# Will this change to a Trainium2 kernel pass its check?

The kernel runs 3 model parts in a row (switch, bloom560, glmedge) on the 8 cores of one Trainium2 chip. It is written with Tile and Bass and kept as a source tree under src/, which a build step joins into one file. The check builds it, runs it in the instruction-level simulator with the race detector on, and compares the outputs with a reference. The source before the change passes.

## The change

~~~diff
--- a/src/bloom560/attention.py
+++ b/src/bloom560/attention.py
@@ -1,8 +1,9 @@
 from src.bloom560.qkv import K, Q, TURNED, V, Projection
-from src.common.softmax import Units
+from src.common.softmax import WIDE, Units
 class Attention(Units):
     units = [(h, i, 128 * i + 128) for c in range(2) for h in range(2) for i in range(4 * c, 4 * c + 4)]
     on_dve = (1, 3, 5, 7, 9, 11, 13)
+    columns = WIDE
     def __init__(self, k, projections):
         super().__init__(k)
         a, self.projections = k.a, projections
--- a/src/bloom560/sections.py
+++ b/src/bloom560/sections.py
@@ -41,7 +41,7 @@
         k, "bloom_mlp",
         pe="ps zeros ones brow2 ident y0b got2 wo2 z3 h3t hid2 y1b " + " ".join(f"wd2_{i}" for i in range(8)),
         act="ps zeros mv2 shift2 z3 h3t gm2f bm2f hid2 cols r3",
-        dve="st2 mv2 shift2 z3 h3t gm2f bm2f junk3 r3 strip3 own3 g3 g3f w3u",
+        dve="st2 mv2 shift2 z3 h3t gm2f bm2f junk3 r3 strip3 g3 g3f w3u",
     ):
         gain = glm_load.load_gain(k)
         touch(k, pe="wo2 wu2_0 wu2_1 wu2_3 wu2_4 wu2_5 wu2_6 wd2_0 wd2_1", act="hid2", dve="z3 h3t")
@@ -53,6 +53,7 @@
         loaded = glm_load.load_gate_up(k) | {"g": gain}
         ready = outproj.norm(k, ticks)
         glm_front.own_rows(k)
+        finished(k, k.dve, "own3")
         gelu = mlp.up(k, ready)
         finished(k, k.pe, *(f"wu2_{i}" for i in range(8)))
         k.pe.wait(nc.sync, k.pe.n)
--- a/src/common/softmax.py
+++ b/src/common/softmax.py
@@ -1,9 +1,11 @@
 from src.common.arena import BF
 from src.common.kernel import ACTF, ALU, chain
-TAKEN, OWN, SUM = (slice(0, 128), slice(2, 130)), (slice(0, 64), slice(63, 127)), (64, 127)
+NARROW = ((slice(0, 65), slice(0, 64), 64), (slice(65, 130), slice(0, 64), 64))
+WIDE = ((slice(0, 128), slice(0, 64), 64), (slice(2, 130), slice(63, 127), 127))
 class Units:
     key = v = s = p = pt = nat = negm = rec = back = None
     units = on_dve = ()
+    columns = NARROW
     def __init__(self, k):
         self.k, self.t = k, {}
     def score(self, u):
@@ -51,14 +53,15 @@
         counter.wait(nc.tensor, tick)
         if u % 4 == 0 and u >= 8:
             k.dve.wait(nc.tensor, self.t["sent", u // 4 - 2])
-        out, v = k.a.bank(6 + u // 4 % 2)[:, 128 * (u % 4) : 128 * (u % 4) + 128], self.v[:].rearrange("p j h e -> p j (h e)")
-        self.t["mix", u] = k.pe(chain(nc, out, ((self.pt[:, u % 2, 128 * j : 128 * j + 128], v[:, j, TAKEN[head]]) for j in range(n // 128))))
+        taken = self.columns[head][0]
+        out, v = k.a.bank(6 + u // 4 % 2)[:, 128 * (u % 4) :][:, 0 : taken.stop - taken.start], self.v[:].rearrange("p j h e -> p j (h e)")
+        self.t["mix", u] = k.pe(chain(nc, out, ((self.pt[:, u % 2, 128 * j : 128 * j + 128], v[:, j, taken]) for j in range(n // 128))))
     def normalize(self, g):
-        k, v, head = self.k, self.k.nc.vector, self.units[4 * g][0]
+        k, v, (_, own, total) = self.k, self.k.nc.vector, self.columns[self.units[4 * g][0]]
         out = k.a.bank(6 + g % 2).rearrange("p (u e) -> p u e", u=4)
         k.pe.wait(v, self.t["mix", 4 * g + 3])
-        k.dve.wait(v, k.dve(v.reciprocal(self.rec[:, 0:4], out[:, :, SUM[head]])))
-        self.t["nat", g] = k.dve(v.tensor_tensor(self.nat[:], out[:, :, OWN[head]], self.rec[:, 0:4].unsqueeze(2).broadcast_to([128, 4, 64]), op=ALU.mult))
+        k.dve.wait(v, k.dve(v.reciprocal(self.rec[:, 0:4], out[:, :, total])))
+        self.t["nat", g] = k.dve(v.tensor_tensor(self.nat[:], out[:, :, own], self.rec[:, 0:4].unsqueeze(2).broadcast_to([128, 4, 64]), op=ALU.mult))
     def send(self, g):
         k, nc = self.k, self.k.nc
         k.dve.wait(nc.tensor, self.t["nat", g])
--- a/src/glmedge/sections.py
+++ b/src/glmedge/sections.py
@@ -10,7 +10,7 @@
     ):
         k.nc.scalar.preload_act_table_set("silu_and_others")
         touch(k, pe="w3g wd3 own3 y1b", act="gate3 part3", dve="x4 hid3")
-        warm(k, 3, 12)
+        warm(k, 3, 10)
         mlp.turn(k)
         warm(k, 3, 3)
         mlp.down(k, mlp.gate_up(k))
--- a/src/schedule.py
+++ b/src/schedule.py
@@ -25,10 +25,10 @@
         on_rank0(k, lambda: store_y0(range(4)))
         exchange(k, [(a.x4n[:], a.z4[1:32:2, :])], repeat="R j f -> S (R j) f")
         store_y1 = rows_to_rank0(k, a.y1b, a.y1all, k.outs[1])
-        on_rank0(k, lambda: store_y1(range(2)))
+        on_rank0(k, lambda: store_y1(range(3)))
         glm.feed(k)
         exchange(k, [(a.parts3[:], a.part3[:])], rearrange="R (S j) f -> S (R j) f", sizes=dict(j=16))
         glm.finish(k)
-        on_rank0(k, lambda: store_y1(range(2, 4)))
+        on_rank0(k, lambda: store_y1(range(3, 4)))
         blocks_to_rank0(k, a.y2b, a.y2all, k.outs[2])
 
--- a/src/switch/sections.py
+++ b/src/switch/sections.py
@@ -44,12 +44,11 @@
             front.square(k, got_x, i, last)
         nc.vector.wait_ge(*got_c)
         gain = k.dve(nc.vector.tensor_copy(a.ga1f[:], a.ga1[:]))
+        folded = qkv.fold_gain(k, got_w, gain, (0, 1))
         r0, terms = front.rstd(k, 0, last)
         k.pool.wait(nc.tensor, filled)
-        warm(k, 3, 6)
+        warm(k, 3, 8)
         rb = front.rows(k, 0, terms)
-        warm(k, 3, 5)
-        folded = qkv.fold_gain(k, got_w, gain, (0, 1))
         for i in (4, 5):
             front.square(k, got_x, i, last)
         k.pool.wait(nc.vector, zeros)
~~~

## Review

The diff changes the column choice in src/common/softmax.py from TAKEN, OWN and SUM to a class attribute with NARROW as the default. This read is to find out how Units uses these columns, which semaphores order mix, normalize and send, and which defaults a subclass would inherit.

~~~text
$ cat -n src/common/softmax.py | sed -n '1,80p'
1	from src.common.arena import BF
2	from src.common.kernel import ACTF, ALU, chain
3	TAKEN, OWN, SUM = (slice(0, 128), slice(2, 130)), (slice(0, 64), slice(63, 127)), (64, 127)
4	class Units:
5	    key = v = s = p = pt = nat = negm = rec = back = None
6	    units = on_dve = ()
7	    def __init__(self, k):
8	        self.k, self.t = k, {}
9	    def score(self, u):
10	        k, nc, (head, tile, n) = self.k, self.k.nc, self.units[u]
11	        if u >= 2:
12	            k.dve.wait(nc.tensor, self.t["max", u - 2])
13	        out = k.a.bank(2 * (u % 2), 2)
14	        for x in range(0, n, 512):
15	            last = nc.tensor.matmul(out[:, x : min(n, x + 512)], self.q(head, tile), self.key[:, x : min(n, x + 512)], start=True, stop=True)
16	        self.t["score", u] = k.pe(last)
17	    def maximum(self, u):
18	        k, v, (head, tile, n) = self.k, self.k.nc.vector, self.units[u]
19	        k.pe.wait(v, self.t["score", u])
20	        if u >= 2:
21	            k.act.wait(v, self.t["exp", u - 2])
22	        self.t["max", u] = k.dve(v.tensor_tensor_reduce(
23	            out=self.s[:, u % 2, 0:n], in0=k.a.bank(2 * (u % 2), 2)[:, 0:n], in1=self.bias(head, tile, n), scale=-1.0, scalar=3.0e38,
24	            op0=ALU.add, op1=ALU.min, accum_out=self.negm[:, u : u + 1],
25	        ))
26	    def exp(self, u):
27	        k, s, n = self.k, self.k.nc.scalar, self.units[u][2]
28	        k.dve.wait(s, self.t["max", u])
29	        if u >= 2:
30	            k.pe.wait(s, self.t["turn", u - 2])
31	        self.t["exp", u] = k.act(s.activation(self.p[:, u % 2, 0:n], self.s[:, u % 2, 0:n], ACTF.Exp, bias=self.negm[:, u : u + 1], scale=-1.0))
32	    def turn(self, u):
33	        k, nc, n = self.k, self.k.nc, self.units[u][2]
34	        k.act.wait(nc.tensor, self.t["exp", u])
35	        if u >= 2:
36	            counter, tick = self.t["copy", u - 2]
37	            counter.wait(nc.tensor, tick)
38	        for j in range(n // 128):
39	            last = nc.tensor.transpose(k.a.bank(4 + u % 2, dtype=BF)[:, 128 * j : 128 * j + 128], self.weights(self.p[:, u % 2, :], j), k.a.ident[:])
40	        self.t["turn", u] = k.pe(last)
41	    def copy(self, u):
42	        k, nc, n = self.k, self.k.nc, self.units[u][2]
43	        eng, c, copy = (nc.vector, k.dve, nc.vector.tensor_copy) if u in self.on_dve else (nc.scalar, k.act, nc.scalar.copy)
44	        k.pe.wait(eng, self.t["turn", u])
45	        if u >= 2:
46	            k.pe.wait(eng, self.t["mix", u - 2])
47	        self.t["copy", u] = c, c(copy(self.pt[:, u % 2, 0:n], k.a.bank(4 + u % 2, dtype=BF)[:, 0:n]))
48	    def mix(self, u):
49	        k, nc, (head, _, n) = self.k, self.k.nc, self.units[u]
50	        counter, tick = self.t["copy", u]
51	        counter.wait(nc.tensor, tick)
52	        if u % 4 == 0 and u >= 8:
53	            k.dve.wait(nc.tensor, self.t["sent", u // 4 - 2])
54	        out, v = k.a.bank(6 + u // 4 % 2)[:, 128 * (u % 4) : 128 * (u % 4) + 128], self.v[:].rearrange("p j h e -> p j (h e)")
55	        self.t["mix", u] = k.pe(chain(nc, out, ((self.pt[:, u % 2, 128 * j : 128 * j + 128], v[:, j, TAKEN[head]]) for j in range(n // 128))))
56	    def normalize(self, g):
57	        k, v, head = self.k, self.k.nc.vector, self.units[4 * g][0]
58	        out = k.a.bank(6 + g % 2).rearrange("p (u e) -> p u e", u=4)
59	        k.pe.wait(v, self.t["mix", 4 * g + 3])
60	        k.dve.wait(v, k.dve(v.reciprocal(self.rec[:, 0:4], out[:, :, SUM[head]])))
61	        self.t["nat", g] = k.dve(v.tensor_tensor(self.nat[:], out[:, :, OWN[head]], self.rec[:, 0:4].unsqueeze(2).broadcast_to([128, 4, 64]), op=ALU.mult))
62	    def send(self, g):
63	        k, nc = self.k, self.k.nc
64	        k.dve.wait(nc.tensor, self.t["nat", g])
65	        turned = k.a.bank(6 + g % 2, dtype=BF)[0:64, 0:512]
66	        for u in range(4):
67	            last = nc.tensor.transpose(turned[:, 128 * u : 128 * u + 128], self.nat[:, u, :], self.back[:])
68	        k.pe.wait(nc.vector, k.pe(last))
69	        out, in_ = self.sent(g, turned)
70	        self.t["sent", g] = k.dve(nc.vector.tensor_copy(out, in_))
71	    def run(self, beside=None):
72	        n = len(self.units)
73	        for step in range(n + 5):
74	            if step < n:
75	                self.score(step)
76	                self.maximum(step)
77	            if 1 <= step <= n:
78	                self.exp(step - 1)
79	            if 2 <= step <= n + 1:
80	                self.turn(step - 2)
~~~

Lines 53-64 show column choice is indexed by head only, and the waits on mix, nat and sent are by tick. The diff puts columns = WIDE only in bloom560/attention.py. This grep is to find which classes derive from Units, and where softmax names, fold_gain, own3, finished, rows_to_rank0 and warm occur.

~~~text
$ grep -rnE 'Units|TAKEN|fold_gain|own3|def finished|def rows_to_rank0|def on_rank0|def warm|def touch|y1all' src
src/bloom560/sections.py:44:        dve="st2 mv2 shift2 z3 h3t gm2f bm2f junk3 r3 strip3 own3 g3 g3f w3u",
src/bloom560/attention.py:2:from src.common.softmax import Units
src/bloom560/attention.py:3:class Attention(Units):
src/switch/sections.py:52:        folded = qkv.fold_gain(k, got_w, gain, (0, 1))
src/switch/sections.py:69:        folded_v = qkv.fold_gain(k, got_w, gain, (2,))
src/switch/attention.py:2:from src.common.softmax import Units
src/switch/attention.py:3:class Attention(Units):
src/switch/qkv.py:12:def fold_gain(k, got, gain, mats):
src/schedule.py:27:        store_y1 = rows_to_rank0(k, a.y1b, a.y1all, k.outs[1])
src/common/warm.py:2:def warm(k, bank, n):
src/common/warm.py:6:def touch(k, pe="", act="", dve="", bank=7):
src/common/order.py:16:def finished(k, counter, *names):
src/common/exchange.py:16:def on_rank0(k, work):
src/common/exchange.py:33:def rows_to_rank0(k, tile, every, out):
src/common/softmax.py:3:TAKEN, OWN, SUM = (slice(0, 128), slice(2, 130)), (slice(0, 64), slice(63, 127)), (64, 127)
src/common/softmax.py:4:class Units:
src/common/softmax.py:55:        self.t["mix", u] = k.pe(chain(nc, out, ((self.pt[:, u % 2, 128 * j : 128 * j + 128], v[:, j, TAKEN[head]]) for j in range(n // 128))))
src/glmedge/sections.py:7:        pe="ps w3g w3u x4n x4 own3 y1b hid3 wd3 zeros ident",
src/glmedge/sections.py:12:        touch(k, pe="w3g wd3 own3 y1b", act="gate3 part3", dve="x4 hid3")
src/glmedge/mlp.py:50:        last = nc.tensor.matmul(a.bank(BANKS[n]), a.own3[0:32, :], a.y1b[0:32, 512 * (n % 2) : 512 * (n % 2) + 512], start=True, stop=False)
src/glmedge/front.py:12:    return k.dve(k.nc.vector.tensor_copy(k.a.own3[:], k.a.strip3[:, bass.ds(112 - k.pid * 16, 128)]))
src/glmedge/plan.py:7:    **stack(WU2 + 24_576, ("y2all", [2048], BF), ("y1all", [8, 1024], BF), ("y2b", [2048], BF)),
src/glmedge/plan.py:12:        ("own3", [128], BF), ("r3", [2], F32), ("g3", [2, 8], BF), ("g3f", [2, 8], F32),
~~~

The grep showed two subclasses of Units, one in src/switch/attention.py, which takes NARROW unless it sets columns itself, and two places where glmedge uses own3 on PE: the touch in glmedge/sections.py line 12 and glmedge/mlp.py line 50. This read is to find the units, key, v and head order in switch attention and whether it sets any columns of its own.

~~~text
$ cat -n src/switch/attention.py | sed -n '1,40p'
1	import concourse.bass as bass
2	from src.common.softmax import Units
3	class Attention(Units):
4	    units = [(0, i, 1024) for i in range(8)] + [(1, i, 1024) for i in range(4)]
5	    on_dve = (1, 3, 5, 7, 9)
6	    def __init__(self, k, values):
7	        super().__init__(k)
8	        a, self.values = k.a, values
9	        self.key, self.v = a.k1, a.v1
10	        self.s, self.p, self.pt, self.nat, self.negm, self.rec, self.back = a.s1, a.p1, a.pt1, a.nat1, a.negm1, a.rec1, a.flip
11	    def mix(self, u):
12	        self.k.act.wait(self.k.nc.tensor, self.values)
13	        super().mix(u)
14	    def q(self, head, tile):
15	        return (self.k.a.qb1 if head else self.k.a.qa1)[:, 128 * tile : 128 * tile + 128]
16	    def bias(self, head, tile, n):
17	        table, at = (self.k.a.bias_b, 128 * (3 - tile)) if head else (self.k.a.bias_a, 128 * (7 - tile))
18	        return table[:, at : at + n]
19	    def weights(self, p, j):
20	        return p[:, 512 * (j // 4) + j % 4 : 512 * (j // 4) + 512 : 4]
21	    def sent(self, g, turned):
22	        mix = self.k.a.mix1
23	        out = mix[0:64, :, 64 * g : 64 * g + 64] if g < 2 else mix[64:128, :, bass.ds(self.k.half * 64, 64)]
24	        return out.rearrange("p s (b j) -> p b s j", b=2), turned.rearrange("p (b s j) -> p b s j", b=2, s=8)
25	def attention(k, ready, values, bias):
26	    for counter, tick in ready:
27	        counter.wait(k.nc.tensor, tick)
28	    for ticket in bias:
29	        k.nc.vector.wait_ge(*ticket)
30	    Attention(k, values).run()
~~~

The earlier grep placed rows_to_rank0 and on_rank0 in src/common/exchange.py, whose row ranges the schedule hunk alters from range(2) to range(3). This read is to find which rows of y1all each store waits for, on what queue, and what semaphore counts it.

~~~text
$ cat -n src/common/exchange.py | sed -n '1,60p'
1	from concourse import mybir
2	from concourse.replica_groups import get_cc_xor_peer_info
3	from src.common.arena import BF
4	from src.common.kernel import CORES
5	def exchange(k, parts, **pattern):
6	    with k.tc.collective(replica_groups=CORES, shared_outs=[out for out, _ in parts], sems=len(parts) + 1) as cc:
7	        for (out, in_), sem in zip(parts, cc.sems):
8	            inc = cc.remote_dma_broadcast_einops(out, in_, remote_sem=sem, local_sem=cc.sems[-1], **pattern)
9	            cc.wait_inc(sem, inc, acquire=[out])
10	            cc.wait_inc(cc.sems[-1], k.nc.gpsimd.remote_dma_broadcast_local_sem_inc, acquire_for_writing=[in_], block_collective=True)
11	def gather_halves(k, halves):
12	    (one, first), (two, second) = halves
13	    pair = k.nc.dram_tensor("gathered", [128, *two.shape[1:]], BF, addr_space="Shared")[:, :, :]
14	    exchange(k, [(one, first), (pair, second)], repeat="R p f -> S p R f")
15	    k.nc.sync.dma_start(out=two, in_=pair)
16	def on_rank0(k, work):
17	    for arm in k.tc.SwitchCoreId([mybir.EngineType.SP], n=128):
18	        if arm.logical % 8 == 0:
19	            work()
20	def to_rank0(k, part, every, place):
21	    tc = k.tc
22	    with tc.collective(replica_groups=CORES, shared_outs=[every], sems=1, stream=part.tensor.name) as cc:
23	        for arm in tc.SwitchCoreId([mybir.EngineType.Pool], n=128):
24	            rank = arm.logical % 8
25	            if rank:
26	                peer = get_cc_xor_peer_info(arm.logical, rank, node_id_4=arm.node_id_4)
27	                route = dict(pid=peer.peer_pid, routing_id=peer.peer_routing_id, dma_engine_mask=peer.peer_dma_mask)
28	                cc.remote_dma(place(rank), part, remote_sem=cc.sems[0], **route)
29	                continue
30	            cc.wait_entry_barrier(synchronizes=[])
31	            masks = [get_cc_xor_peer_info(arm.logical ^ r, r, node_id_4=arm.node_id_4).peer_dma_mask for r in range(1, 8)]
32	            cc.wait_inc(cc.sems[0], sum(mask.bit_count() for mask in masks), acquire=[every])
33	def rows_to_rank0(k, tile, every, out):
34	    sync, n = k.nc.sync, tile.shape[1]
35	    through_hbm = every is None
36	    every = k.nc.dram_tensor(f"{tile.display_name}_all", [8, 128, n], BF) if through_hbm else every
37	    rows = out[:, :].rearrange("(b r j) f -> b j r f", b=4, r=8)
38	    sync.dma_start(out=rows[:, :, 0, :], in_=tile[:])
39	    def store(blocks):
40	        for b in blocks:
41	            part = every[1:, 32 * b : 32 * b + 32, :].rearrange("r j f -> j r f") if through_hbm else every[32 * b : 32 * b + 32, 1:, :]
42	            sync.dma_start(out=rows[b, :, 1:, :], in_=part)
43	    to_rank0(k, tile[:], every[:, :, :], (lambda rank: every[rank, :, :]) if through_hbm else (lambda rank: every[:, rank, :]))
44	    return store
45	def blocks_to_rank0(k, tile, every, out):
46	    k.nc.sync.dma_start(out=out[0:16, :], in_=tile[0:16, :])
47	    to_rank0(k, tile[0:16, :], every[:, :], lambda rank: every[16 * rank : 16 * rank + 16, :])
48	    on_rank0(k, lambda: k.nc.sync.dma_start(out=out[16:, :], in_=every[16:, :]))
~~~

Switch attention sets no columns, so it takes NARROW, and lines 9-10 name v1 and nat1. exchange.py lines 32-43 show stores per block of 32 rows on SP, reading every after acquire. The earlier grep found fold_gain at qkv.py line 12. Which engines, waits and tiles does it use, and how is v1 laid out?

~~~text
$ cat -n src/switch/qkv.py | sed -n '1,75p'
1	import concourse.bass as bass
2	from src.common.kernel import ACTF, ALU, chain
3	from src.switch.config import KT
4	def natural(half):
5	    return half.rearrange("p (i t q) -> p t q i", i=4, q=32)
6	def tiles(half, back=False):
7	    x = half.rearrange("p (t u) -> p t u", t=4)
8	    return (x[:, :, ::-1] if back else x).rearrange("p t (q i) -> p t q i", i=4)
9	def load_w(k, names):
10	    a, ins = k.a, k.ins
11	    return {m: k.stream.load(a.w_raw, a.w_raw[:, m, :, :], ins[f"switch_w_{'qkv'[m]}"][:, :].rearrange("(p k) c -> p k c", p=128)) for m in names}
12	def fold_gain(k, got, gain, mats):
13	    nc, a, v, s = k.nc, k.a, k.nc.vector, k.nc.scalar
14	    for eng in (v, s):
15	        for m in mats:
16	            eng.wait_ge(*got[m])
17	        k.dve.wait(eng, gain)
18	    for t in range(KT):
19	        g = a.ga1f[:, t : t + 1]
20	        m = slice(mats[0], mats[-1] + 1)
21	        last_v = v.tensor_scalar_mul(a.w_qkv[:, t, m, 0:64], a.w_raw[:, m, t, bass.ds(k.half * 128, 64)], g)
22	        last_s = s.activation(a.w_qkv[:, t, m, 64:128], a.w_raw[:, m, t, 64:128], ACTF.Copy, scale=g)
23	    return k.dve(last_v), k.act(last_s)
24	def project(k, m, n, ready, folded):
25	    nc, a = k.nc, k.a
26	    for i in range(4 * n, 4 * n + 4):
27	        ready[i][0].wait(nc.tensor, ready[i][1])
28	    k.dve.wait(nc.tensor, folded[0])
29	    k.act.wait(nc.tensor, folded[1])
30	    return k.pe(chain(nc, a.bank(2 * m + n), ((a.w_qkv[:, t, m, :], a.h1t[:, t, 512 * n : 512 * n + 512]) for t in range(KT))))
31	def scale(k, m, n, projected):
32	    a, v, cols, bank = k.a, k.nc.vector, slice(512 * n, 512 * n + 512), k.a.bank(2 * m + n)
33	    k.pe.wait(v, projected)
34	    if m:
35	        return k.dve(v.tensor_tensor(tiles(a.k1[:, cols]), natural(bank), natural(a.rb1[:, cols]), op=ALU.mult))
36	    out = tiles(a.qa1[0:64, cols], back=True)
37	    return k.dve(v.scalar_tensor_tensor(out, natural(bank[0:64, :]), 0.125, natural(a.rb1[0:64, cols]), op0=ALU.mult, op1=ALU.mult))
38	def query_b(k):
39	    a, v = k.a, k.nc.vector
40	    q, rb = a.ps[64:128, bass.ds(k.half * 512, 512)], a.rb1[64:128, bass.ds(k.half * 512, 512)]
41	    return k.dve(v.scalar_tensor_tensor(tiles(a.qb1[64:128, :], back=True), natural(q), 0.125, natural(rb), op0=ALU.mult, op1=ALU.mult))
42	def project_v(k, n, folded, r1, ones, free):
43	    nc, a, pe, s = k.nc, k.a, k.pe, k.nc.scalar
44	    k.dve.wait(nc.tensor, folded[0])
45	    k.act.wait(nc.tensor, folded[1])
46	    free[0].wait(nc.tensor, free[1])
47	    out = a.bank(6 + n)
48	    for i in range(4):
49	        tok = slice(512 * n + 128 * i, 512 * n + 128 * i + 128)
50	        last = chain(nc, out[:, 128 * i : 128 * i + 128], ((a.h1t[:, t, tok], a.w_qkv[:, t, 2, :]) for t in range(KT)))
51	    pe.wait(s, pe(last))
52	    k.pool.wait(s, ones)
53	    k.act.wait(s, r1)
54	    for i in range(4):
55	        last = s.activation(a.v1[:, 4 * n + i, :, 0:64], out[:, 128 * i : 128 * i + 128].rearrange("p (h e) -> p h e", h=2), ACTF.Copy, scale=a.r1[:, 4 * n + i : 4 * n + i + 1])
56	    return k.act(last)
~~~

The diff moves fold_gain ahead of front.rstd in src/switch/sections.py and changes the warm counts. This read is to find what stands around that place: got_w, got_c, zeros and filled, which waits precede it, and what the section declares for the vector engine.

~~~text
$ cat -n src/switch/sections.py | sed -n '1,80p'
1	from src.bloom560 import load as bloom_load
2	from src.bloom560 import prepare
3	from src.common import columns, constants
4	from src.common.norm import LN_EXP
5	from src.common.order import finished, section
6	from src.common.warm import touch, warm
7	from src.switch import attention, experts, front, load, outproj, qkv, route
8	def attend(k):
9	    nc, a = k.nc, k.a
10	    with section(
11	        k, "switch_attention",
12	        pe="ps ident zeros x1all h1t r1h r1l w_qkv qa1 qb1 k1 p1 pt1 v1 nat1 flip",
13	        act="ps x1all junk_s r1 rb1 h1t w_qkv w_raw ga1f v1 s1 negm1 p1 pt1",
14	        dve="ps ga1 gm1 ga1f gm1f x1all junk_v r1 rb1 h1t w_qkv w_raw k1 qa1 qb1 row16 same16 count counti bias_a bias_b s1 negm1 pt1 rec1 nat1 mix1",
15	        pool=constants.ALL + " gx2 bx2 wext2 r1 r1h r1l v1 mix1 qa1 qb1",
16	    ):
17	        nc.scalar.preload_act_table_set(LN_EXP)
18	        ident, filled, late = constants.build(k)
19	        ones = k.pool(nc.gpsimd.memset(a.v1[:, :, :, 64:65], 1.0))
20	        for tile in (a.qa1, a.qb1, a.mix1):
21	            zeros = k.pool(nc.gpsimd.memset(tile[:], 0.0))
22	        left_out = prepare.zero(k)
23	        got_x = front.load_x(k, 0)
24	        got_c = columns.direct(k, a.ga1, "switch_g_a", 6)
25	        got_w = qkv.load_w(k, (1, 0))
26	        got_x |= front.load_x(k, 1)
27	        got_w |= qkv.load_w(k, (2,))
28	        k.find_index()
29	        got_b = load.load_bias(k)
30	        load.load_out_projection(k)
31	        load.load_own_tokens(k)
32	        route.load_gates(k)
33	        got_m = columns.direct(k, a.gm1, "switch_g_m", 6)
34	        load.load_expert(k)
35	        bloom_load.load_qkv(k, left_out)
36	        bloom_load.load_vectors(k)
37	        columns.load_turned(k)
38	        bloom_load.load_out_projection(k)
39	        bloom_load.load_up(k, (0,))
40	        k.pool.wait(nc.tensor, ident)
41	        ready, last = {}, {}
42	        for i in range(4):
43	            front.turn(k, got_x, ready, i)
44	            front.square(k, got_x, i, last)
45	        nc.vector.wait_ge(*got_c)
46	        gain = k.dve(nc.vector.tensor_copy(a.ga1f[:], a.ga1[:]))
47	        r0, terms = front.rstd(k, 0, last)
48	        k.pool.wait(nc.tensor, filled)
49	        warm(k, 3, 6)
50	        rb = front.rows(k, 0, terms)
51	        warm(k, 3, 5)
52	        folded = qkv.fold_gain(k, got_w, gain, (0, 1))
53	        for i in (4, 5):
54	            front.square(k, got_x, i, last)
55	        k.pool.wait(nc.vector, zeros)
56	        keys = qkv.project(k, 1, 0, ready, folded)
57	        k.act.wait(nc.tensor, rb)
58	        queries = qkv.project(k, 0, 0, ready, folded)
59	        k.act.wait(nc.vector, rb)
60	        qkv.scale(k, 1, 0, keys)
61	        qkv.scale(k, 0, 0, queries)
62	        for i in range(4, 8):
63	            front.turn(k, got_x, ready, i)
64	        for i in (6, 7):
65	            front.square(k, got_x, i, last)
66	        r1, terms = front.rstd(k, 1, last)
67	        keys = qkv.project(k, 1, 1, ready, folded)
68	        rb = front.rows(k, 1, terms)
69	        folded_v = qkv.fold_gain(k, got_w, gain, (2,))
70	        k.act.wait(nc.tensor, rb)
71	        queries = qkv.project(k, 0, 1, ready, folded)
72	        k.act.wait(nc.vector, rb)
73	        qkv.scale(k, 1, 1, keys)
74	        qkv.scale(k, 0, 1, queries)
75	        queries = qkv.query_b(k)
76	        v0 = qkv.project_v(k, 0, folded_v, r0, ones, ready[6])
77	        v1 = qkv.project_v(k, 1, folded_v, r1, ones, ready[7])
78	        attention.attention(k, [(k.dve, queries), (k.pool, late)], v1, got_b)
79	        nc.vector.wait_ge(*got_m)
80	        k.dve(nc.vector.tensor_copy(a.gm1f[:], a.gm1[:]))
~~~

The grep placed finished at src/common/order.py line 16, which the diff calls with k.dve and own3 in the bloom section in place of the tile's entry in the dve list. This read is to find what finished does to a tile and what ordering it gives, and what the section lists mean.

~~~text
$ cat -n src/common/order.py | sed -n '1,60p'
1	from contextlib import contextmanager
2	class Counter:
3	    def __init__(self, tc, name, engine):
4	        self.sem, self.engine, self.n = tc.alloc_semaphore(name), engine, 0
5	        self.seen = {}
6	    def __call__(self, ins, by=1):
7	        ins.then_inc(self.sem, by)
8	        self.n += by
9	        return self.n
10	    def wait(self, engine, tick):
11	        if tick > self.seen.get(engine, 0):
12	            engine.wait_ge(self.sem, tick)
13	            self.seen[engine] = tick
14	    def reset(self):
15	        self.n, self.seen = 0, {}
16	def finished(k, counter, *names):
17	    k.early.setdefault((counter.sem, counter.n), []).extend(getattr(k.a, x)[:] for x in names)
18	@contextmanager
19	def section(k, name, **uses):
20	    counters = dict(pe=k.pe, act=k.act, dve=k.dve, pool=k.pool)
21	    for c in counters.values():
22	        c.reset()
23	    k.stream.reset()
24	    k.early, done = {}, {}
25	    with k.tc.tile_critical(name=name, done=done):
26	        yield
27	        for which, names in uses.items():
28	            c = counters[which]
29	            assert c.n, (name, which)
30	            done.setdefault((c.sem, c.n), []).extend(getattr(k.a, x)[:] for x in names.split())
31	        for key, tensors in (*k.early.items(), *k.stream.done.items()):
32	            done.setdefault(key, []).extend(tensors)
~~~

Counter.wait in order.py lines 10-13 skips ticks already seen, so before the change the PE wait on folded at qkv.py line 29 followed rows in ACT order and also covered rb; after it, folded precedes rb. Key projection then writes bank 2 before line 57 waits rb. fold_gain's tiles are ga1f, w_raw and w_qkv. sections.py line 50 calls front.rows: which banks do rows, rstd, turn and square use, and with which waits?

~~~text
$ cat -n src/switch/front.py | sed -n '1,75p'
1	from src.common.arena import BF
2	from src.common.kernel import ACTF, ALU
3	from src.common.norm import mean_square
4	from src.switch.config import D, EPS, KT
5	ON_ACT = (1, 3, 4, 5, 7)
6	def load_x(k, half):
7	    x, got = k.ins["switch_x"][512 * half : 512 * half + 512, :].rearrange("(p i) f -> p i f", i=4), {}
8	    for i in (0, 2):
9	        ticket = k.stream.load(k.a.x1all, k.a.x1all[:, 4 * half + i : 4 * half + i + 2, :], x[:, i : i + 2, :])
10	        got |= {4 * half + i: ticket, 4 * half + i + 1: ticket}
11	    return got
12	def turn(k, got, ready, i):
13	    nc, a, pe = k.nc, k.a, k.pe
14	    nc.tensor.wait_ge(*got[i])
15	    if i >= 4:
16	        ready[i - 4][0].wait(nc.tensor, ready[i - 4][1])
17	    turned = a.bank(4 + i % 4, dtype=BF)[:, 0:D]
18	    for t in range(KT):
19	        last = nc.tensor.transpose(turned[:, 128 * t : 128 * t + 128], a.x1all[:, i, t::KT], a.ident[:])
20	    tick = pe(last)
21	    eng, c, copy = (nc.scalar, k.act, nc.scalar.copy) if i in ON_ACT else (nc.vector, k.dve, nc.vector.tensor_copy)
22	    pe.wait(eng, tick)
23	    ready[i] = c, c(copy(a.h1t[:, :, 128 * i : 128 * i + 128], turned.rearrange("p (k t) -> p k t", k=KT)))
24	def square(k, got, i, last):
25	    nc, a = k.nc, k.a
26	    eng, c, junk = (nc.scalar, k.act, a.junk_s) if i % 2 else (nc.vector, k.dve, a.junk_v)
27	    eng.wait_ge(*got[i])
28	    c.wait(eng, last.get(c, 0))
29	    last[c] = c(mean_square(nc, eng, junk[:], a.x1all[:, i, :], D, a.r1[:, i : i + 1]))
30	def rstd(k, half, last):
31	    nc, a, s, g, act, pool = k.nc, k.a, k.nc.scalar, k.nc.gpsimd, k.act, k.pool
32	    cols = slice(4 * half, 4 * half + 4)
33	    k.dve.wait(s, last[k.dve])
34	    act.wait(s, last[act])
35	    act.wait(s, act(s.activation(a.r1[:, cols], a.r1[:, cols], ACTF.Ln, bias=EPS)))
36	    r1 = act(s.activation(a.r1[:, cols], a.r1[:, cols], ACTF.Exp, scale=-0.5))
37	    act.wait(g, r1)
38	    pool.wait(g, pool(g.tensor_copy(a.r1h[:, cols], a.r1[:, cols])))
39	    return r1, pool(g.tensor_tensor(a.r1l[:, cols], a.r1[:, cols], a.r1h[:, cols], op=ALU.subtract))
40	def rows(k, half, terms):
41	    nc, a = k.nc, k.a
42	    k.pool.wait(nc.tensor, terms)
43	    for i in range(4):
44	        for term in (a.r1h, a.r1l):
45	            row = term[:, 4 * half + i : 4 * half + i + 1].broadcast_to([128, 128])
46	            last = nc.tensor.matmul(a.bank(half)[:, 128 * i : 128 * i + 128], row, a.ident[:], start=term is a.r1h, stop=term is a.r1l)
47	    k.pe.wait(nc.scalar, k.pe(last))
48	    return k.act(nc.scalar.copy(a.rb1[:, 512 * half : 512 * half + 512], a.bank(half)))
~~~

front.py line 46 puts rows(0) in bank 0, while qkv.py line 30 puts the first keys in bank 2, and turn uses banks 4 to 7; sections.py line 57 still waits rb before queries reach bank 0. NARROW gives switch head 1 the slice 65 to 130, an odd start. Does the library restrict the alignment or size of a matmul operand?

~~~text
$ grep -rnE '(align|odd |even |multiple of (2|4)|% 4|% 2).*|moving.*(byte|offset)' lib/concourse/bass.py
(library or docs, not printed)
~~~

The question on operand alignment goes also to the pages on the chip, since NARROW in the diff starts head 1 at column 65 of v1. Does any page in docs name a rule for the start address or free size of the moving operand, or a rule for early entries in done of tile_critical?

~~~text
$ grep -rnE '[Aa]lign|odd (byte|address|offset|column|element)|moving|done=|done\b.*(sem|critical)' docs
(library or docs, not printed)
~~~

The lib grep named no matmul alignment line, and docs/trainium-docs/engines/06-advanced-details.md lines 138-139 give, for PSUM access, a start rule by element size for VectorE and ScalarE, so the PE rule stays open there. The docs grep pointed to programming-models/02-tile.md lines 135-160 on done. Does an early tick for own3 suffice, and what must a listed value cover?

~~~text
$ cat -n docs/trainium-docs/programming-models/02-tile.md | sed -n '116,166p'
(library or docs, not printed)
~~~

02-tile.md says that, for a section with done=, Tile has later code that depends on what the body did with a listed tile wait for the values under which it is listed. Moving own3 to an early value weakens glmedge's PE wait on DVE at its touch, and the bloom list printed in the diff has ps under pe and act, not dve. Do the lines naming y1b, z3, h3t, r3 or w3u show DVE reading PSUM after own_rows with no later PE or ACT tick covering it?

~~~text
$ grep -rnE 'y1b|a\.(z3|h3t|w3u|g3f|r3|junk3|strip3)\b|[^a-z_]mlp\.[a-z]|glm_front\.' src
src/bloom560/sections.py:30:        glm_front.constants(k)
src/bloom560/sections.py:42:        pe="ps zeros ones brow2 ident y0b got2 wo2 z3 h3t hid2 y1b " + " ".join(f"wd2_{i}" for i in range(8)),
src/bloom560/sections.py:55:        glm_front.own_rows(k)
src/bloom560/sections.py:56:        gelu = mlp.up(k, ready)
src/bloom560/sections.py:63:        done = mlp.down(k, gelu, late)
src/bloom560/sections.py:64:        glm_front.scale(k, *glm_front.round_rows(k, done))
src/bloom560/mlp.py:17:                last = nc.tensor.matmul(bank[:, 128 * (m % 4) : 128 * (m % 4) + 128], w[:, 128 * m : 128 * m + 128], a.h3t[:, t, :], start=t == 0, stop=t == KT - 1)
src/bloom560/plan.py:17:    **stack(A0 + 38_944, ("y1b", [1024], BF), ("brow2", [2, 1024], BF), end=A0 + 45_088),
src/bloom560/outproj.py:32:    first = dve(v.tensor_scalar(a.z3[:, 0:512], a.ps[:, 0:512], a.mv2[:, 0:1], a.mv2[:, 1:2], op0=ALU.subtract, op1=ALU.mult))
src/bloom560/outproj.py:34:    second = act(s.activation(a.z3[:, 512:1024], a.ps[:, 512:1024], ACTF.Identity, bias=a.shift2[:], scale=a.mv2[:, 1:2]))
src/bloom560/outproj.py:41:            last = nc.tensor.transpose(zt[:, 64 * (t - odd) : 64 * (t - odd) + 128], a.z3[:, t::KT], a.ident[:])
src/bloom560/outproj.py:44:            tile, out, g, b = zt[:, 64 * (t - odd) : 64 * (t - odd) + 128], a.h3t[:, t, :], a.gm2f[:, t : t + 1], a.bm2f[:, t : t + 1]
src/schedule.py:27:        store_y1 = rows_to_rank0(k, a.y1b, a.y1all, k.outs[1])
src/glmedge/sections.py:7:        pe="ps w3g w3u x4n x4 own3 y1b hid3 wd3 zeros ident",
src/glmedge/sections.py:12:        touch(k, pe="w3g wd3 own3 y1b", act="gate3 part3", dve="x4 hid3")
src/glmedge/sections.py:14:        mlp.turn(k)
src/glmedge/sections.py:16:        mlp.down(k, mlp.gate_up(k))
src/glmedge/sections.py:21:        k.pe.wait(k.nc.sync, mlp.add_up(k))
src/glmedge/mlp.py:10:        dve.wait(v, dve(v.tensor_copy(a.g3f[:], a.g3[:])))
src/glmedge/mlp.py:13:    w = a.w3g if name == "gate" else a.w3u
src/glmedge/mlp.py:15:        last = v.tensor_scalar_mul(w[:, 0, t, :], w[:, 0, t, :], a.g3f[:, 0, t : t + 1])
src/glmedge/mlp.py:18:        last = v.scalar_tensor_tensor(w[:, 0, t, :], w[:, 1, t, :], a.g3f[:, 1, t : t + 1], w[:, 0, t, :], op0=ALU.mult, op1=ALU.add)
src/glmedge/mlp.py:33:        for i, w in enumerate((a.w3g, a.w3u)):
src/glmedge/mlp.py:50:        last = nc.tensor.matmul(a.bank(BANKS[n]), a.own3[0:32, :], a.y1b[0:32, 512 * (n % 2) : 512 * (n % 2) + 512], start=True, stop=False)
src/glmedge/front.py:9:    pool.wait(g, pool(g.memset(a.strip3[:], 0.0)))
src/glmedge/front.py:10:    pool(g.affine_select(out=a.strip3[:], in_=a.strip3[:], pattern=[[-2, 240]], compare_op=ALU.not_equal, fill=1.0, base=223, channel_multiplier=1))
src/glmedge/front.py:12:    return k.dve(k.nc.vector.tensor_copy(k.a.own3[:], k.a.strip3[:, bass.ds(112 - k.pid * 16, 128)]))
src/glmedge/front.py:17:    one = dve(v.tensor_copy(a.y1b[:, lo:mid], a.ps[:, lo:mid]))
src/glmedge/front.py:18:    finished(k, dve, "y1b")
src/glmedge/front.py:20:    dve(mean_square(nc, v, a.junk3[:], a.y1b[:, lo:mid], R, a.r3[:, 0:1]))
src/glmedge/front.py:22:    two = act(s.copy(a.y1b[:, mid:hi], a.ps[:, mid:hi]))
src/glmedge/front.py:23:    finished(k, act, "y1b")
src/glmedge/front.py:26:    dve.wait(v, dve(mean_square(nc, v, a.junk3[:], a.y1b[:, mid:hi], R, a.r3[:, 1:2])))
src/glmedge/front.py:27:    dve.wait(s, dve(v.tensor_scalar(a.r3[:, 0:1], a.r3[:, 0:1], a.r3[:, 1:2], EPS, op0=ALU.add, op1=ALU.add)))
src/glmedge/front.py:28:    act.wait(s, act(s.activation(a.r3[:, 0:1], a.r3[:, 0:1], ACTF.Ln)))
src/glmedge/front.py:29:    return two, act(s.activation(a.r3[:, 0:1], a.r3[:, 0:1], ACTF.Exp, scale=-0.5))
src/glmedge/front.py:32:    k.dve(k.nc.vector.tensor_scalar_mul(k.a.z4[0:32, :], k.a.y1b[0:32, :], k.a.r3[0:32, 0:1]))
src/glmedge/load.py:6:    for name, tile in (("gate", a.w3g), ("up", a.w3u)):
~~~

The grep shows front.py lines 17-18 list y1b under a DVE tick right after DVE's copy from ps, and glmedge/sections.py line 12 makes PE touch y1b, so that PSUM read stays covered. Where w3g is listed after folding was not read and stays open.

## Verdict

1. Columns: src/switch/attention.py sets none, so it takes NARROW. Head 1 old columns were 2+63=65 to 2+127=129 exclusive, sum at 129; new ones are 65+0=65 to 65+64=129, sum at 129. Same data; normalize reads columns 0 to 64, which mix writes. Bloom keeps the old slices. The PE rule for an odd start was not read; likely harmless.
2. fold_gain moves ahead of rstd and rows. rstd and rows issue nothing on DVE, so DVE order stays. Formerly PE's wait on folded (qkv.py 29) also covered rb. Now keys can start earlier, but they write bank 2*1+0=2, while rows(0) uses bank 0 (front.py 46); queries to bank 0 wait rb at sections.py 57, a higher ACT tick, so the wait is real. Turn's copies are covered by ready.
3. own3 is written by one DVE instruction with its own tick (front.py 12) and read in glmedge/mlp.py 50. The early value covers it. At its touch PE no longer waits through own3 for the last DVE tick, the weightiest risk (w3u, which PE also uses, stays in that dve list): DVE's PSUM copy precedes the y1b tick (front.py 17-18), which PE still touches. Whether w3g's folding has its own listed tick was not read: open, likely covered.
4. Stores: blocks 0-2 then 3 cover all four, on SP after y1all's acquire; the grep shows y1all stacked between y2all and y2b (glmedge/plan.py 7); what else uses those bytes was not read, open. Warm counts change only PE filler.
5. Result: passes.

Forecast: passes.

## The check

~~~text
tile_stack_switch_bloom560_glmedge.py: 40 modules, 1547 lines
Relative error of output 0 in the simulator: 4.050e-03
Relative error of output 1 in the simulator: 6.743e-03
Relative error of output 2 in the simulator: 7.995e-03
1 passed
~~~

## What the pass rests on

The changed kernel passes with the race detector on. The order that the fold_gain hunk loads most is PE's wait on rb in src/switch/sections.py before queries overwrite bank 0, formerly covered by folded. This read is to find whether the changed file still has that wait and which lines stand between it and rows.

~~~text
$ cat -n src/switch/sections.py | sed -n '42,76p'
42	        for i in range(4):
43	            front.turn(k, got_x, ready, i)
44	            front.square(k, got_x, i, last)
45	        nc.vector.wait_ge(*got_c)
46	        gain = k.dve(nc.vector.tensor_copy(a.ga1f[:], a.ga1[:]))
47	        folded = qkv.fold_gain(k, got_w, gain, (0, 1))
48	        r0, terms = front.rstd(k, 0, last)
49	        k.pool.wait(nc.tensor, filled)
50	        warm(k, 3, 8)
51	        rb = front.rows(k, 0, terms)
52	        for i in (4, 5):
53	            front.square(k, got_x, i, last)
54	        k.pool.wait(nc.vector, zeros)
55	        keys = qkv.project(k, 1, 0, ready, folded)
56	        k.act.wait(nc.tensor, rb)
57	        queries = qkv.project(k, 0, 0, ready, folded)
58	        k.act.wait(nc.vector, rb)
59	        qkv.scale(k, 1, 0, keys)
60	        qkv.scale(k, 0, 0, queries)
61	        for i in range(4, 8):
62	            front.turn(k, got_x, ready, i)
63	        for i in (6, 7):
64	            front.square(k, got_x, i, last)
65	        r1, terms = front.rstd(k, 1, last)
66	        keys = qkv.project(k, 1, 1, ready, folded)
67	        rb = front.rows(k, 1, terms)
68	        folded_v = qkv.fold_gain(k, got_w, gain, (2,))
69	        k.act.wait(nc.tensor, rb)
70	        queries = qkv.project(k, 0, 1, ready, folded)
71	        k.act.wait(nc.vector, rb)
72	        qkv.scale(k, 1, 1, keys)
73	        qkv.scale(k, 0, 1, queries)
74	        queries = qkv.query_b(k)
75	        v0 = qkv.project_v(k, 0, folded_v, r0, ones, ready[6])
76	        v1 = qkv.project_v(k, 1, folded_v, r1, ones, ready[7])
~~~

PE would overwrite bank 0 after the key matmuls without that wait, so the way in which the race detector decides matters. This grep is to find whether the docs name a RaceCondition class or page and whether it orders accesses by semaphores or by simulated time.

~~~text
$ grep -rnE 'RaceCondition|race detector|race_detect|happens.before' docs
(library or docs, not printed)
~~~

The file still has the wait at line 56, with rows at line 51 and nothing between that makes PE wait for ACT's copy: keys wait only ready and folded, both given to ACT or DVE before rows. The docs grep pointed to memories/02-psum.md line 206, which says that the simulator's race detector reports a bank conflict where two engines use the same PSUM bank in the same quadrant of 32 partitions with no order between them. Does removal of line 56 alone make the check fail?

Line 56 of src/switch/sections.py makes PE wait until ACT has copied bank 0 into rb1 (front.py line 48) before the query matmuls write bank 0. Before the change the wait on folded came after rows on ACT and already covered rb, so line 56 added nothing. With fold_gain ahead of rows it is the wait that orders this pair. Without it the queries follow the keys on PE with no order after ACT's copy, so the race detector should report ACT's read of bank 0 against PE's write.

~~~diff
--- a/src/switch/sections.py
+++ b/src/switch/sections.py
@@ -53,7 +53,6 @@
             front.square(k, got_x, i, last)
         k.pool.wait(nc.vector, zeros)
         keys = qkv.project(k, 1, 0, ready, folded)
-        k.act.wait(nc.tensor, rb)
         queries = qkv.project(k, 0, 0, ready, folded)
         k.act.wait(nc.vector, rb)
         qkv.scale(k, 1, 0, keys)
~~~

A data race in the run is likely: the race detector should report PE's query matmul writing PSUM bank 0 against ACT's copy to rb1 in front.py line 48, as a RaceCondition or a PSUM bank conflict.

~~~text
tile_stack_switch_bloom560_glmedge.py: 40 modules, 1546 lines
E   concourse.bass_interp.WorkerRaceCondition: Worker process crashed during simulation: 1 (exit code 1), 2 (exit code 1), 3 (exit code 1), 4 (exit code 1), 5 (exit code 1), 6 (exit code 1), 7 (exit code 1), 8 (exit code 1)
E   Worker 1 raised bass_rust.PsumBankConflict: PSUM bank conflict (core 0): PE WRITE(ps) and the earlier Activation READ(ps) both use PSUM bank 0, partitions 0-31, and nothing orders them: the earlier instruction is Activation instruction #13 and engine PE is only synchronized with Activation instructions through #12. Two engines may not access one 2048-byte PSUM bank within the same 32-partition quadrant at the same time, reads included and whether or not their bytes overlap (here partitions 0-127 on Activation and 0-127 on PE): the bank is one single-ported RAM per partition and the hardware does not arbitrate. On trn2 the NEFF runs to completion and NRT reports TRAINIUM_NC_ERROR_TYPE_PSUM_COLLISION (NRT_EXEC_COMPLETED_WITH_ERR, code 1004), a colliding read can return corrupted data and a colliding Activation or DVE write is mostly dropped; measured for every pairing of a PE write, an Activation read or write and a DVE read or write in one block, clean across quadrants and across banks. Order the two with a semaphore wait, or put them on different banks. (neuron-cc's scheduler fen
E   Prior Instruction I-492 : ACT TensorCopy wait:S[pe]>=5 out=[dt.float32@timed_kernel/rb1_118_set:[[1024, 128], [1, 512]]] in=[dt.float32@ps_set:[[4096, 128], [1, 512]]]  update:S[act]++1 layer=timed_kernel
E   Current Instruction I-510 :  PE Matmult out=[dt.float32@ps_set:[[4096, 128], [1, 512]]] in=[dt.bfloat16@timed_kernel/h1t_117_set:[[6144, 128], [1, 512]], dt.bfloat16@timed_kernel/w_qkv_111_set:[[2304, 128], [1, 128]]] start_tensor_calc=True stop_tensor_calc=False tile_size=(128, 128) tile_position=(0, 0)  layer=timed_kernel
E   Prior READ AP: PhysicalAccessPattern(ap=[[4096, 128], [1, 512]], offset=0, dtype=dt.float32, dynamic_ap_info=None, memref='ps', memsetref='ps_set', shape_register=None, bass_ap=None)
E   Current WRITE AP: PhysicalAccessPattern(ap=[[4096, 128], [1, 512]], offset=0, dtype=dt.float32, dynamic_ap_info=None, memref='ps', memsetref='ps_set', shape_register=None, bass_ap=None)
E   Prior Instruction Traceback:
E     File "test_sim_stack_switch_bloom560_glmedge.py", line 1161, in test_tile_stack_switch_bloom560_glmedge
E       _rtest()
E     File "test_sim_stack_switch_bloom560_glmedge.py", line 867, in test_tile_stack_switch_bloom560_glmedge
E       _ret = tile_stack_switch_bloom560_glmedge_kernel(tc, ins, outs)
E     File "src/main.py:29, in tile_stack_switch_bloom560_glmedge_kernel
E       schedule__run(k)
E     File "src/schedule.py:10, in schedule__run
E       switch_sections__attend(k)
E     File "src/switch/sections.py:51, in switch_sections__attend
E       rb = switch_front__rows(k, 0, terms)
E     File "src/switch/front.py:48, in switch_front__rows
E       return k.act(nc.scalar.copy(a.rb1[:, 512 * half : 512 * half + 512], a.bank(half)))
E   Current Instruction Traceback:
E     File "test_sim_stack_switch_bloom560_glmedge.py", line 1161, in test_tile_stack_switch_bloom560_glmedge
E       _rtest()
E     File "test_sim_stack_switch_bloom560_glmedge.py", line 867, in test_tile_stack_switch_bloom560_glmedge
E       _ret = tile_stack_switch_bloom560_glmedge_kernel(tc, ins, outs)
E     File "src/main.py:29, in tile_stack_switch_bloom560_glmedge_kernel
E       schedule__run(k)
E     File "src/schedule.py:10, in schedule__run
E       switch_sections__attend(k)
E     File "src/switch/sections.py:56, in switch_sections__attend
E       queries = switch_qkv__project(k, 0, 0, ready, folded)
E     File "src/switch/qkv.py:30, in switch_qkv__project
E       return k.pe(common_kernel__chain(nc, a.bank(2 * m + n), ((a.w_qkv[:, t, m, :], a.h1t[:, t, 512 * n : 512 * n + 512]) for t in range(switch_config__KT))))
E     File "src/common/kernel.py:24, in common_kernel__chain
E       last = nc.tensor.matmul(out, lhsT, rhs, start=i == 0, stop=i == len(pairs) - 1)
E   (The other workers' errors are in this exception's `raised`, and on stderr.)
1 failed
~~~

## Why

In src/switch/sections.py, rows(0) has ACT copy PSUM bank 0 into rb1, and the first query matmuls on PE then write bank 0. Before the change, fold_gain stood after rows, so PE's wait on folded[1], a later ACT tick, already covered that copy. The change moves fold_gain ahead, and the wait on rb at line 56 then orders the pair. The changed kernel passed; with that line alone removed, the check raised PsumBankConflict, with PE synchronized with ACT through #12 and the copy being #13. The runs do not isolate the column slices, the early own3 tick, the y1all stores or the warm counts. In these versions, the first queries' write to bank 0 held where PE had waited for an ACT tick at or after the copy, and failed where its ACT waits ended before it.

Read before the verdict: src/common/softmax.py:1-80, src/switch/attention.py:1-40, src/common/exchange.py:1-60, src/switch/qkv.py:1-75, src/switch/sections.py:1-80, src/common/order.py:1-60, src/switch/front.py:1-75, docs/trainium-docs/programming-models/02-tile.md:116-166.
